# Will this change to a Trainium2 kernel pass its check?

The kernel runs 3 model parts in a row (tinystar, lstm, stablelm) on the 8 cores of one Trainium2 chip. It is written with Tile and Bass and kept as a source tree under src/, which a build step joins into one file. The check builds it, runs it in the instruction-level simulator with the race detector on, and compares the outputs with a reference. The source before the change passes.

## The change

~~~diff
--- a/src/common/stream.py
+++ b/src/common/stream.py
@@ -15,7 +15,7 @@
         self.core, self.items, self.next, self.slot, self.count = core, list(items), 0, 0, 0
         self.landed = [core.tc.alloc_semaphore(f"landed{i}") for i in range(SEMAPHORES)]
         self.tiles, self.marks, self.gate, self.sections = {}, {}, None, []
-    def open(self, name, marks):
+    def open(self, name, marks=(None, None)):
         self.marks[name], self.marks[name + "+"] = marks
     def start(self, name):
         while name not in self.tiles:
@@ -33,7 +33,7 @@
         item, core = self.items[self.next], self.core
         self.next += 1
         if isinstance(item, Gate):
-            self.gate = self.marks[item.name]
+            self.gate = self.marks[item.name] or self.gate
             return
         if item.spot is None:
             spot, at = "ring", self.slot % SLOTS * SLOT
--- a/src/late.py
+++ b/src/late.py
@@ -1,8 +1,8 @@
 from src.stablelm.layer import Attention
 from src.tinystar import handover
 LATE = """
-    d0 r0 d1 k2  r1 p0 d2 k1  s r2 d3 k1 b1 b1  r3 b3 b1 b1 k2 b1 o d4 p2 r4 k4 d5 p3 r5 k3 b1  b1 p4 b1 b1
-    b1 d6 m6 y b2 p5  d7 r7 p6 v c b1 p7
+    d0 r0 k2 d1  r1 p0 d2 k1  s r2 d3 k2 b1 k2 b1  r3 b3 b1 b1 d4 b1 o k2 p2 r4 k2 d5 b1  b1 p3 b1 b1
+    r5 d6 p4 b1 m6 y d7 b2 p5  r7 p6 v c b1 p7
 """
 def late_layers(core, lstm, keys, angles, y0, outs):
     attention = kept = last = None
--- a/src/loads.py
+++ b/src/loads.py
@@ -12,17 +12,14 @@
     kv1, q1, o1, up1, down1 = tinystar.loads(ins, 1)
     return [
         kv0, q0,
-        Gate("kv0"), o0, *up0, *down0,
-        Gate("h0"), kv1, q1, o1,
-        Gate("sums0"), up1[0],
-        Gate("kv1"), up1[1], *down1, w_in, w_back, keys[0],
-        Gate("h1"), *keys[1:4],
-        Gate("xt"), lstm_o, *keys[4:6], sq,
-        Gate("state0"), sk,
-        Gate("state1"), keys[6],
-        Gate("state2"), sv, *keys[7:9],
-        Gate("state3"), *keys[9:12],
-        Gate("state4"), *keys[12:], *values[0:2],
-        Gate("state5"), so, *values[2:],
+        Gate("kv0"), o0, *up0, *down0, *keys[0:2],
+        Gate("h0"), kv1, q1, *keys[2:4],
+        Gate("sums0"), o1, keys[4],
+        Gate("kv1"), *up1, *down1, w_in,
+        Gate("h1"), w_back, keys[5],
+        Gate("sums1"), lstm_o,
+        Gate("xt"), *keys[6:8], sq, sk, sv, *keys[8:], *values[0:2], so,
+        Gate("qkv"), *values[2:8],
+        Gate("scores0"), *values[8:],
     ]
 
--- a/src/lstm/layer.py
+++ b/src/lstm/layer.py
@@ -33,8 +33,6 @@
         self.gates[t].recur(self.states[t], self.w_back)
         self.cell, mine = self.gates[t].close(self.cell, self.gate_bias)
         self.states[t + 1] = following.share(mine)
-        if t > 4:
-            self.core.stream.run_ahead(20)
     def project(self, t):
         part, place = self.input.part_of(t)
         if place == 0:
--- a/src/lstm/plan.py
+++ b/src/lstm/plan.py
@@ -5,6 +5,7 @@
     ("step", 3456),
     ("y1_mine", 2048),
     ("y1", 4096),
+    ("y0t", 1408),
 ]
 WEIGHTS = {"w_in": 46080, "w_back": 54272, "lstm_o": 62464}
 BANKS = {"gates": (0, 1, 3), "rows": (3, 1, 1)}
--- a/src/schedule.py
+++ b/src/schedule.py
@@ -41,6 +41,7 @@
                 first.append(lstm_weights.turn_gate_biases(core, "up"))
             elif norm == "a1":
                 core.stable_gains.turn("total")
+                keys.turn_groups(1, "SS")
             elif norm == "m1":
                 keys.turn_groups(1, "SS")
         x, lstm_input = tinystar.run(core, x, load_rest, idle)
@@ -48,7 +49,8 @@
         lstm_input.send_first(y0)
         keys.role = "late"
         core.nc.scalar.preload_act_table(ACT.Exp)
-        keys.turn_groups(2)
+        core.stream.run_ahead(30)
+        keys.turn_groups(3)
         core.warm(6, "rows")
         late_layers(core, Lstm(core, *first, late[1], lstm_input), keys, late[2], y0, outs)
 
--- a/src/stablelm/layer.py
+++ b/src/stablelm/layer.py
@@ -35,6 +35,8 @@
         project.rotated(core, bank[:, i, :], angles, qk[:, i, :, :], name)
     value = arena.bank("odd", [P, MINE], F32, name="sv_bank")
     project.project(core, h, "v", value[:])
+    core.stream.open("qkv")
+    core.stream.run_ahead(20)
     yield
     project.turned_queries(core, qk[:, 0, :, :], queries)
     yield
--- a/src/stablelm/scores.py
+++ b/src/stablelm/scores.py
@@ -34,6 +34,8 @@
     out = core.arena.tile("scores", [P, SEQS, 4], F32, name="scores")
     for half in range(SEQS // HALF):
         score_half(core, keys, queries, out, half)
+        core.stream.open(f"scores{half}")
+        core.stream.run_ahead(20)
         yield
     return out
 
--- a/src/tinystar/attend.py
+++ b/src/tinystar/attend.py
@@ -105,6 +105,8 @@
                     self.spread_tops(after)
                 self.weights(after, first)
             self.gather_values(b, j)
+            if n > max(TOPS):
+                self.core.warm(1, "wide", turn=n)
             if j == 0 and n:
                 self.turn(blocks[n - 1][0])
             if j == 2 * b + 1:
--- a/src/tinystar/output.py
+++ b/src/tinystar/output.py
@@ -4,7 +4,7 @@
 HALVES = columns(WIDTH, WIDTH // 2)
 def attention_output(core, i, x, mix):
     w, nc = core.stream.get(f"o{i}"), core.nc
-    core.warm(6, "total")
+    core.warm(4, "total")
     for turn, (lo, hi) in enumerate(HALVES):
         bank = core.arena.bank("queries", [P, WIDTH // 2], F32, turn=turn, name=f"o{i}_bank{turn}")
         pairs = [(mix[:, k, :], w[:, k, lo:hi]) for k in range(PAIRS)]
--- a/src/tinystar/plan.py
+++ b/src/tinystar/plan.py
@@ -14,7 +14,7 @@
     ("wkv", 1536),
 ]
 IN_RING = [("h_in", 1536), ("partial", 3072), ("partial_in", 3072)]
-SHARED = {"const_raw": "hid", "kv": "mixed", "x_first": "mix", "gains_rows": "x", "y0t": "hid"}
+SHARED = {"const_raw": "hid", "kv": "mixed", "x_first": "mix", "gains_rows": "x"}
 BANKS = {
     "wide": (0, 2, 2),
     "queries": (0, 1, 2),
~~~

## Review

The diff gives y0t a line of its own in src/lstm/plan.py, drops its sharing with hid in src/tinystar/plan.py, and rewrites the gates of src/loads.py. This read of src/common/stream.py, changed by the first hunk, is to show how a Gate, its marks and the semaphores govern each load.

~~~text
$ cat -n src/common/stream.py | sed -n '1,80p'
1	from src.common.order import wait_for
2	from src.common.ring import SLOT, SLOTS
3	from src.common.types import BF16
4	SEMAPHORES = 12
5	IN_FLIGHT = 4
6	RUN = 4608
7	class Load:
8	    def __init__(self, name, shape, parts, spot=None, at=0, run=RUN):
9	        self.name, self.shape, self.parts, self.spot, self.at, self.run = name, shape, parts, spot, at, run
10	class Gate:
11	    def __init__(self, name):
12	        self.name = name
13	class Stream:
14	    def __init__(self, core, items):
15	        self.core, self.items, self.next, self.slot, self.count = core, list(items), 0, 0, 0
16	        self.landed = [core.tc.alloc_semaphore(f"landed{i}") for i in range(SEMAPHORES)]
17	        self.tiles, self.marks, self.gate, self.sections = {}, {}, None, []
18	    def open(self, name, marks):
19	        self.marks[name], self.marks[name + "+"] = marks
20	    def start(self, name):
21	        while name not in self.tiles:
22	            self._step()
23	    def run_ahead(self, count):
24	        for _ in range(count):
25	            if self.next == len(self.items) or (isinstance(self.items[self.next], Gate) and self.items[self.next].name not in self.marks):
26	                return
27	            self._step()
28	    def get(self, name, ahead=4):
29	        self.start(name)
30	        self.run_ahead(ahead)
31	        return self.tiles[name]
32	    def _step(self):
33	        item, core = self.items[self.next], self.core
34	        self.next += 1
35	        if isinstance(item, Gate):
36	            self.gate = self.marks[item.name]
37	            return
38	        if item.spot is None:
39	            spot, at = "ring", self.slot % SLOTS * SLOT
40	            self.slot += 1
41	        else:
42	            spot, at = item.spot, item.at
43	        tile = core.arena.tile(spot, item.shape, BF16, at=at, name=f"w_{item.name}")
44	        landed = self.landed[self.count % SEMAPHORES]
45	        self.count += 1
46	        done = {(landed, 16 * len(item.parts)): [tile[:]]}
47	        with core.tc.tile_critical(name=f"load_{item.name}", done=done) as section:
48	            for pick, source in item.parts:
49	                core.nc.sync.dma_start(out=pick(tile), in_=source, max_dma_last_dim=item.run).then_inc(landed, 16)
50	        if self.gate is not None:
51	            wait_for(core.tc, section, self.gate.ins.name, "bulk loads wait for the exchange")
52	        self.sections.append(section)
53	        if len(self.sections) > IN_FLIGHT:
54	            wait_for(core.tc, section, self.sections[-1 - IN_FLIGHT].name, "an exchange queues behind loads in flight")
55	        self.tiles[item.name] = tile
56	def whole(tile):
57	    return tile[:]
~~~

Lines 35 to 37 replace the gate by the named mark, and with a None mark the changed code keeps the previous gate; line 36 raises a KeyError if a load is forced past an unopened name. This grep, from the method names in stream.py, is to list openers and consumers.

~~~text
$ grep -rnE 'stream\.|\.arena\.tile\(|y0t|Gate\(|run_ahead|arena\.ring|SHARED' src
src/tinystar/handover.py:7:    y0 = core.arena.tile("y0", [P, WIDTH], BF16, name="y0")
src/tinystar/handover.py:15:            self.tiles.append(core.arena.tile("xt", [P, 8, KT, n], BF16, at=at, name=f"xt{first}"))
src/tinystar/handover.py:22:        bank = arena.bank("narrow", [P, KT, TOKENS], BF16, turn=0, name="y0t_bank")
src/tinystar/handover.py:26:        first = arena.tile("y0t", [P, KT, hi - lo], BF16, at=0, name="y0t_first")
src/tinystar/handover.py:29:        self.core.stream.open("xt", self.send(0, self.exchange, 0))
src/tinystar/handover.py:30:        rest = arena.tile("y0t", [P, len(PARTS) - 1, KT, STEP], BF16, at=512, name="y0t_rest")
src/tinystar/output.py:6:    w, nc = core.stream.get(f"o{i}"), core.nc
src/tinystar/layer.py:11:    raw = core.arena.tile("x_first", [P, WIDTH], BF16, name="x_first")
src/tinystar/layer.py:27:    raw, x = x, core.arena.tile("x", [P, WIDTH], F32, name="x")
src/tinystar/layer.py:30:        every = core.arena.tile("kv_all", [P, 8, 2 * HEAD], BF16, name=f"kv_all{i}")
src/tinystar/layer.py:44:            core.stream.start("up00")
src/tinystar/project.py:21:    w = core.stream.get(f"kv{i}")
src/tinystar/project.py:29:    core.stream.open(f"kv{i}", exchange.send(mine[:], "R (j m) f -> S (R m) j f", sizes={"m": 16}))
src/tinystar/project.py:32:    w = core.stream.get(f"q{i}")
src/tinystar/plan.py:17:SHARED = {"const_raw": "hid", "kv": "mixed", "x_first": "mix", "gains_rows": "x", "y0t": "hid"}
src/tinystar/ffn.py:10:    h = core.arena.tile("h_in", [P, KT, TOKENS], BF16, name=f"h_in{i}")
src/tinystar/ffn.py:11:    sums = core.arena.tile("partial_in", [P, WIDTH], F32, name=f"partial_in{i}")
src/tinystar/ffn.py:34:    core.stream.open(f"h{i}", exchange.send(h[:], 0))
src/tinystar/ffn.py:36:    ups = [core.stream.get(f"up{i}{j}", ahead=0) for j in range(CHUNKS)]
src/tinystar/ffn.py:37:    downs = [core.stream.get(f"down{i}{j}", ahead=0) for j in range(CHUNKS)]
src/tinystar/ffn.py:38:    core.stream.run_ahead(4)
src/tinystar/ffn.py:45:    core.stream.open(f"sums{i}", exchange.send(partial[:], 1))
src/tinystar/ffn.py:47:    core.stream.run_ahead(4)
src/tinystar/attend.py:9:        self.mix = core.arena.tile("mix", [P, PAIRS, TOKENS], BF16, name=f"mix{i}")
src/tinystar/attend.py:33:            self.negmax[b] = self.core.arena.tile("small", [P, TILES], BF16, at=192 + 32 * b, name=f"max{self.i}{b}")
src/tinystar/attend.py:60:        pt = core.arena.tile("pt", [P, ROWS], BF16, at=768 * (j % 4), name=f"pt{self.i}{b}{j}")
src/tinystar/attend.py:73:        rec = core.arena.tile("small", [P, TILES], F32, at=320 + 32 * (self.closed % 2), name=f"rec{self.i}{b}")
src/tinystar/attend.py:77:        mixed = self.mixed[b] = core.arena.tile("mixed", [P, TILES, HEAD], BF16, at=384 * place, name=f"mixed{self.i}{b}")
src/schedule.py:22:        core.stream.start("q0")
src/common/core.py:13:        self.half = self.arena.tile("fixed", [P, 1], F32, name="half")
src/common/stream.py:23:    def run_ahead(self, count):
src/common/stream.py:30:        self.run_ahead(ahead)
src/common/stream.py:43:        tile = core.arena.tile(spot, item.shape, BF16, at=at, name=f"w_{item.name}")
src/common/plan.py:35:for table in (tinystar.SHARED, stablelm.SHARED):
src/common/vectors.py:5:        self.rows = core.arena.tile(spot + "_rows", [sum(v.shape[0] for _, v in vectors), P * blocks], BF16, name=spot + "_rows")
src/common/vectors.py:10:        self.tile = core.arena.tile(spot, [P, blocks, self.count], F32, name=spot)
src/common/vectors.py:24:        self.tile = core.arena.tile(spot, [1, sum(sizes)], BF16, name=spot)
src/lstm/step.py:24:            core.arena.tile("step", [P, SEQS], F32, at=384 * n, name=f"{name}{t}") for n, name in enumerate(names))
src/lstm/step.py:32:        mine = core.arena.tile("state_mine", [P, SEQS], BF16, at=192 * (t % 2), name=f"mine{t}")
src/lstm/step.py:34:        after = core.arena.tile("cell", [P, SEQS], F32, at=384 * ((t + 1) % 2), name=f"cell{t + 1}")
(83 lines in all)
~~~

The 40 printed lines show openers for kv, h, sums and xt at project.py:29, ffn.py:34 and 45 and handover.py:29; 43 further lines were cut, so the demand order stays open. src/tinystar/handover.py:26 and 30 allocate y0t with offsets 0 and 512. This read of src/common/plan.py, whose line 35 consumes SHARED, is to show which regions overlap.

~~~text
$ cat -n src/common/plan.py | sed -n '1,60p'
1	from src.common.ring import SLOT, SLOTS
2	from src.lstm import plan as lstm
3	from src.stablelm import plan as stablelm
4	from src.tinystar import plan as tinystar
5	SBUF_BYTES = 192 * 1024
6	BANK_BYTES = 2048
7	SPOTS = {}
8	BANKS = tinystar.BANKS | lstm.BANKS | stablelm.BANKS
9	def lay(first, table, limit=SBUF_BYTES):
10	    for name, size in table:
11	        assert name not in SPOTS and first % 32 == 0, name
12	        SPOTS[name] = (first, size)
13	        first += size
14	    assert first <= limit, f"{table[-1][0]} ends at {first}, {first - limit} bytes too far"
15	    return first
16	RING = lay(0, [
17	    ("fixed", 32),
18	    ("consts", 2688),
19	    ("gains", 384),
20	    ("stable_gains", 128),
21	    ("angles", 32),
22	    ("rows_late", 2560),
23	    ("small", 1024),
24	    *lstm.FIXED,
25	    *stablelm.FIXED,
26	])
27	KEYS = lay(RING, [("ring", SLOT * (SLOTS + 1))])
28	WORK = lay(KEYS, [("keys", 65536)])
29	lay(RING + SLOT * SLOTS, tinystar.IN_RING, KEYS)
30	lay(WORK, tinystar.WORK)
31	lay(WORK, lstm.WORK + stablelm.WORK)
32	GAP = RING + stablelm.GAP
33	lay(GAP, stablelm.EARLY, GAP + stablelm.GAP_BYTES)
34	lay(GAP, stablelm.LATE, GAP + stablelm.GAP_BYTES)
35	for table in (tinystar.SHARED, stablelm.SHARED):
36	    for spot, owner in table.items():
37	        SPOTS[spot] = SPOTS[owner]
~~~

Lines 30 and 31 of src/common/plan.py overlay the work of tinystar with that of lstm and stablelm, lines 33 and 34 overlay stablelm's EARLY and LATE at GAP, and the keys region ends at WORK; the line of y0t is in the lstm table, whose heading is unseen. This grep of the plan tables is to show each offset from WORK.

~~~text
$ grep -rnE '^    \("[a-z]|^    \*|^(WORK|FIXED|GAP|GAP_BYTES|EARLY|IN_RING|WEIGHTS|SLOTS?|SHARED|RING|BANKS|[A-Z]+_AT) *=|^(import|LATE = \[)' src
src/tinystar/plan.py:1:WORK = [
src/tinystar/plan.py:2:    ("kt", 4096),
src/tinystar/plan.py:3:    ("vo", 2048),
src/tinystar/plan.py:4:    ("qt", 3072),
src/tinystar/plan.py:5:    ("x", 3072),
src/tinystar/plan.py:6:    ("xn", 1536),
src/tinystar/plan.py:7:    ("h", 1536),
src/tinystar/plan.py:8:    ("kv_all", 2048),
src/tinystar/plan.py:9:    ("pt", 3072),
src/tinystar/plan.py:10:    ("mix", 1536),
src/tinystar/plan.py:11:    ("mixed", 768),
src/tinystar/plan.py:12:    ("hid", 6144),
src/tinystar/plan.py:13:    ("rows", 9728),
src/tinystar/plan.py:14:    ("wkv", 1536),
src/tinystar/plan.py:16:IN_RING = [("h_in", 1536), ("partial", 3072), ("partial_in", 3072)]
src/tinystar/plan.py:17:SHARED = {"const_raw": "hid", "kv": "mixed", "x_first": "mix", "gains_rows": "x", "y0t": "hid"}
src/tinystar/plan.py:18:BANKS = {
src/common/consts.py:1:import numpy as np
src/common/consts.py:5:ONES_AT = 2304
src/common/plan.py:8:BANKS = tinystar.BANKS | lstm.BANKS | stablelm.BANKS
src/common/plan.py:16:RING = lay(0, [
src/common/plan.py:17:    ("fixed", 32),
src/common/plan.py:18:    ("consts", 2688),
src/common/plan.py:19:    ("gains", 384),
src/common/plan.py:20:    ("stable_gains", 128),
src/common/plan.py:21:    ("angles", 32),
src/common/plan.py:22:    ("rows_late", 2560),
src/common/plan.py:23:    ("small", 1024),
src/common/plan.py:24:    *lstm.FIXED,
src/common/plan.py:25:    *stablelm.FIXED,
src/common/plan.py:28:WORK = lay(KEYS, [("keys", 65536)])
src/common/plan.py:32:GAP = RING + stablelm.GAP
src/common/ring.py:1:SLOT = 9216
src/common/ring.py:2:SLOTS = 7
src/lstm/output.py:5:EARLY = 2
src/lstm/plan.py:1:FIXED = [("state", 3072), ("cell", 768), ("state_mine", 384), ("h0", 2048), ("c0", 256), ("lstm_b_o", 256), ("gate_bias", 32)]
src/lstm/plan.py:2:WORK = [
src/lstm/plan.py:3:    ("xt", 9216),
src/lstm/plan.py:4:    ("x_mine", 1536),
src/lstm/plan.py:5:    ("step", 3456),
(75 lines in all)
~~~

For tinystar the rows give mix 20480 to 22016 after WORK; for lstm, 9216 + 1536 + 3456 + 2048 + 4096 puts y0t at 20352, end 21760, so y0t crosses the end of pt and most of mix, and the stablelm table moves by 1408. This read of src/tinystar/handover.py, from its y0t lines, is to show: does y0t_rest at offset 512 fit in 1408 bytes, and who reads it?

~~~text
$ cat -n src/tinystar/handover.py | sed -n '1,60p'
1	from src.common.exchange import Exchange, store_on_first
2	from src.common.types import BF16, P
3	from src.tinystar.config import KT, TOKENS, WIDTH
4	FIRST, STEP = 32, 12
5	PARTS = [(0, 2), *((t, t + 1) for t in range(2, 8))]
6	def round_output(core, x):
7	    y0 = core.arena.tile("y0", [P, WIDTH], BF16, name="y0")
8	    core.nc.vector.tensor_copy(y0[:], x[:])
9	    return y0
10	class Input:
11	    def __init__(self, core):
12	        self.core, self.tiles, self.packed, at = core, [], [], 0
13	        for first, stop in PARTS:
14	            n = STEP * (stop - first)
15	            self.tiles.append(core.arena.tile("xt", [P, 8, KT, n], BF16, at=at, name=f"xt{first}"))
16	            at += 16 * KT * n
17	        self.exchange = Exchange(core, [self.out(0)])
18	    def out(self, part):
19	        return self.tiles[part][:].rearrange("p r k m -> p r (k m)")
20	    def send_first(self, y0):
21	        arena, nc, at = self.core.arena, self.core.nc, 0
22	        bank = arena.bank("narrow", [P, KT, TOKENS], BF16, turn=0, name="y0t_bank")
23	        for k in range(KT):
24	            nc.tensor.transpose(bank[:, k, :], y0[:, k * P : (k + 1) * P], self.core.consts.eye[:])
25	        lo, hi = FIRST, FIRST + STEP * PARTS[0][1]
26	        first = arena.tile("y0t", [P, KT, hi - lo], BF16, at=0, name="y0t_first")
27	        nc.vector.tensor_copy(first[:], bank[:, :, lo:hi])
28	        self.packed = [first[:].rearrange("p k m -> p (k m)")]
29	        self.core.stream.open("xt", self.send(0, self.exchange, 0))
30	        rest = arena.tile("y0t", [P, len(PARTS) - 1, KT, STEP], BF16, at=512, name="y0t_rest")
31	        nc.vector.tensor_copy(rest[:], bank[:, :, hi:].rearrange("p k (t m) -> p t k m", m=STEP))
32	        self.packed += [rest[:, i].rearrange("p k m -> p (k m)") for i in range(len(PARTS) - 1)]
33	    def send(self, part, exchange, place):
34	        return exchange.send(self.packed[part], "R p f -> S p R f", part=place)
35	    def part_of(self, t):
36	        return next((i, t - first) for i, (first, stop) in enumerate(PARTS) if t < stop)
37	    def at(self, t, k):
38	        part, place = self.part_of(t)
39	        return self.tiles[part][:, :, k % KT, STEP * place : STEP * (place + 1)]
40	def send_output(core, y0):
41	    rows = core.nc.dram_tensor("y0_first", [8 * P, WIDTH], BF16)
42	    slots = rows[:, :].rearrange("(m c) d -> c m d", c=8)
43	    Exchange(core, firsts=[(rows[:, :], lambda rank: slots[rank])]).send_to_first({0: y0[:]})
44	    return rows
45	def store_output(core, rows, out):
46	    store_on_first(core, core.nc.sync, out[:, :], rows[:, :])
~~~

Line 26 at 0 and line 30 at 512 need KT: mix, 1536 bytes, suggests 6, likely; then 512 + 6 * 6 * 12 * 2 is 1376, within 1408. packed at line 32 keeps y0t_rest alive for later sends, whose caller is unprinted. The grep left the stablelm rows cut. This read of src/stablelm/plan.py, imported at common/plan.py:3, asks: what follows y0t and shifts by 1408, and where do the values spots lie?

~~~text
$ cat -n src/stablelm/plan.py | sed -n '1,50p'
1	FIXED = [("stable_gains_rows", 2048)]
2	WORK = [
3	    ("y0", 1536),
4	    ("values", 8192),
5	    ("sx", 2048),
6	    ("query_blocks", 2048),
7	    ("v_new", 512),
8	    ("scores", 2048),
9	    ("top", 256),
10	    ("spread_max", 512),
11	]
12	SHARED = {"weight_sums": "smix_all", "y2_mine": "v_new", "smix": "spread_max"}
13	WEIGHTS = {"sk": 0, "sv": 8192, "so": 16384, "sq": 64512}
14	GAP, GAP_BYTES = 24576, 20480
15	EARLY = [
16	    ("sxn", 2048),
17	    ("sh", 4096),
18	    ("qk", 1024),
19	    ("turning", 1024),
20	    ("product", 1024),
21	    ("angles_cast", 64),
22	]
23	LATE = [
24	    ("shifted", 2048),
25	    ("weight_blocks", 4096),
26	    ("new_diagonal", 1024),
27	    ("srec", 2048),
28	    ("smix_half", 2048),
29	    ("smix_all", 4096),
30	    ("y2", 4096),
31	]
32	BANKS = {"late": (5, 1, 2), "qk": (7, 1, 1), "odd": (4, 1, 1)}
33	def values_spot(group):
34	    if group < 2:
35	        return "values", 4096 * group
36	    if group < 4:
37	        return "ring", WEIGHTS["sq"] + 4096 * (group - 2)
38	    return ("ring", 4096 * (group - 4)) if group < 8 else ("keys", 4096 * (group - 8))
~~~

From WORK, y0t ends at 21760, y0 at 23296, values at 31488, spread_max at 38912. So values misses y0t now but crosses hid (22784 to 28928) and rows (28928 to 38656), and groups from 8 on lie in keys. Hazards: values 1 over rows, values from 8 over unread keys, the warm bank wide, blocked queues. This grep asks: who allocates or fetches these tiles?

~~~text
$ grep -rnE '"(rows|keys|values|wide|hid|wkv)"|turn_groups|def warm|def wait_for|f"(k|key|keys|v|values)\{|values_spot|class Keys|def tile|def bank|s\[qkvo\]"|get\("s' src
src/main.py:21:def tile_stack_tinystar_lstm_stablelm_kernel(tc, ins, outs):
src/tinystar/layer.py:28:    core.warm(26, "wide")
src/tinystar/project.py:33:    banks = [arena.bank("wide", [P, 3, TOKENS], F32, turn=j, name=f"q{i}_bank{j}") for j in range(2)]
src/tinystar/plan.py:12:    ("hid", 6144),
src/tinystar/plan.py:13:    ("rows", 9728),
src/tinystar/plan.py:14:    ("wkv", 1536),
src/tinystar/plan.py:17:SHARED = {"const_raw": "hid", "kv": "mixed", "x_first": "mix", "gains_rows": "x", "y0t": "hid"}
src/tinystar/plan.py:19:    "wide": (0, 2, 2),
src/tinystar/weights.py:12:    ], spot="wkv")
src/tinystar/ffn.py:35:    own, other = (arena.tile("hid", [P, BLOCKS, TOKENS], BF16, at=3072 * n, name=f"hid{i}{n}") for n in range(2))
src/tinystar/attend.py:12:    def bank(self, role, shape, dtype, name):
src/tinystar/attend.py:36:        bank = self.bank("wide", [P, 8, P], F32, f"s{b}{t}")
src/schedule.py:27:        core.rows = Rows(core, "rows", tinystar_weights.row_vectors(ins), core.nc.scalar)
src/schedule.py:45:                keys.turn_groups(1, "SS")
src/schedule.py:51:        keys.turn_groups(2)
src/schedule.py:52:        core.warm(6, "rows")
src/common/arena.py:8:    def tile(self, spot, shape, dtype, at=0, name=None):
src/common/arena.py:14:    def bank(self, role, shape, dtype, turn=0, name=None):
src/common/core.py:17:    def warm(self, n, role, turn=0):
src/common/core.py:21:    def warm_on(self, moving, n, role):
src/common/order.py:3:def wait_for(tc, later, earlier, reason):
src/common/consts.py:46:def tile_split():
src/common/plan.py:28:WORK = lay(KEYS, [("keys", 65536)])
src/lstm/output.py:18:    bank = core.arena.bank("rows", [SEQS, P], F32, name=f"y1_{t}_bank")
src/lstm/output.py:25:    exchange = Exchange(core, [rows[:].rearrange("s r t u -> s r (t u)")], stream="rows")
src/lstm/output.py:28:    core.stream.open("rows", exchange.send(flat, "R (c j) f -> S (j c) R f", sizes={"c": 8}))
src/lstm/plan.py:10:BANKS = {"gates": (0, 1, 3), "rows": (3, 1, 1)}
src/late.py:25:            keys.turn_groups(int(value), "SS" if attention else "VS")
src/stablelm/mix.py:20:    values = {g: core.stream.get(f"values{g}", ahead=0) for g in groups}
src/stablelm/output.py:14:    w, bank = core.stream.get("so"), core.arena.bank("late", [P, MINE], F32, name="y2_bank")
src/stablelm/plan.py:4:    ("values", 8192),
src/stablelm/plan.py:33:def values_spot(group):
src/stablelm/plan.py:35:        return "values", 4096 * group
src/stablelm/plan.py:38:    return ("ring", 4096 * (group - 4)) if group < 8 else ("keys", 4096 * (group - 8))
src/stablelm/cache.py:4:from src.stablelm.plan import values_spot
src/stablelm/cache.py:11:    return Load(f"keys{g}", [P, GROUP_SEQS, 2, P], [(flat, group(ins["stablelm_k_past"], g))], "keys", 4096 * g)
src/stablelm/cache.py:13:    return Load(f"values{g}", [P, GROUP_SEQS, 2, P], [(flat, group(ins["stablelm_v_past"], g))], *values_spot(g))
src/stablelm/cache.py:14:class Keys:
src/stablelm/cache.py:19:        tile = core.stream.get(f"keys{g}", ahead=1)
src/stablelm/cache.py:28:    def turn_groups(self, n, engines="VS"):
~~~

The list shows rows fetched at schedule.py:27, values placed by values_spot through cache.py:13, keys taken at cache.py:19 with ahead=1, wide banks at project.py:33 and attend.py:36; the caller that sends each later packed y0t part was not shown. src/lstm/layer.py, whose run_ahead line the diff removes, is next: when are the later y0t parts sent, and what order do project and recur need?

~~~text
$ cat -n src/lstm/layer.py | sed -n '1,75p'
1	from src.common.exchange import store_on_first
2	from src.common.types import BF16, P
3	from src.lstm.config import KT, SEQS, STEPS
4	from src.lstm.output import EARLY, OwnInputs, project_rows, rows_on_first, share_rows, store_early_rows
5	from src.lstm.step import Gates, NextState
6	from src.lstm.weights import merge_repeated_inputs
7	class Lstm:
8	    def __init__(self, core, state, cell, gate_bias, output_bias, lstm_input):
9	        self.core, self.input, self.cell, self.gate_bias, self.output_bias = core, lstm_input, cell, gate_bias, output_bias
10	        self.states = {0: state}
11	        stream = core.stream
12	        self.w_in, self.w_back, self.w_o = stream.get("w_in"), stream.get("w_back"), stream.get("lstm_o")
13	        merge_repeated_inputs(core, self.w_in)
14	        self.own = OwnInputs(core, lstm_input)
15	        self.rows = core.arena.tile("y1_mine", [SEQS, STEPS, P], BF16, name="y1_mine")
16	        self.gates, self.early, self.sent, self.last = {}, None, [], None
17	    def drive(self, t):
18	        self.gates[t] = Gates(self.core, t)
19	        self.gates[t].drive(self.input, self.w_in)
20	    def step(self, t):
21	        ahead = t + 1 if t + 2 < STEPS else 0
22	        following = NextState(self.core, t, [self.input.out(ahead)] if ahead else [], exchange=self.last)
23	        self._step(t, following)
24	        if ahead:
25	            self.core.stream.open(f"state{t}", self.input.send(ahead, following.exchange, 1))
26	    def step_with_last_exchange(self, t, outs, firsts):
27	        last = self.core.arena.tile("xt", [P, KT, SEQS], BF16, name="last_state")
28	        following = NextState(self.core, t, [*outs, last[:]], firsts)
29	        self._step(t, following)
30	        self.last = last, following.exchange
31	        return following.exchange
32	    def _step(self, t, following):
33	        self.gates[t].recur(self.states[t], self.w_back)
34	        self.cell, mine = self.gates[t].close(self.cell, self.gate_bias)
35	        self.states[t + 1] = following.share(mine)
36	        if t > 4:
37	            self.core.stream.run_ahead(20)
38	    def project(self, t):
39	        part, place = self.input.part_of(t)
40	        if place == 0:
41	            self.own.order(part)
42	        project_rows(self.core, t, self.own.tile, self.states[t + 1], self.w_o, self.output_bias, self.rows[:, t, :])
43	    def share(self):
44	        self.early = share_rows(self.core, self.rows[:, 0:EARLY, :], lambda: self.project(EARLY - 1))
45	    def open_rows(self, first, stop):
46	        rows, slots = rows_on_first(self.core, first, stop)
47	        self.sent.append((first, stop, rows))
48	        return slots
49	    def store(self, out):
50	        first, stop, rows = self.sent.pop(0)
51	        store_on_first(self.core, self.core.nc.sync, out[SEQS * first : SEQS * stop, :], rows[:, :])
52	    def store_early(self, out):
53	        store_early_rows(self.core, self.early, out)
~~~

Lines 20 to 25 send part t + 1 from y0t_rest inside step t, through t = 5, so y0t stays live there; lines 38 to 42 show project reading states[t + 1]. The order in late.py is still to be compared. The diff also warms bank wide inside attend.py, whose line 36 allocates the same role. This read asks: can that warm bank replace scores still to be read?

~~~text
$ cat -n src/tinystar/attend.py | sed -n '1,80p'
1	from src.common.consts import LEFT
2	from src.common.types import ACT, ALU, BF16, F32, P, XY
3	from src.tinystar.config import BLOCK_ROWS, BLOCK_TOKENS, HEAD, PAIRS, PHASE_TOKENS, ROWS, SCALE, TILES, TOKENS
4	ORDER = (2, 3, 1, 0)
5	TOPS = {-1: (3, 0), 1: (3, 1), 3: (3, 2), 6: (1, 0), 7: (1, 1), 8: (1, 2), 9: (0, 0), 10: (0, 1), 11: (0, 2)}
6	class Attention:
7	    def __init__(self, core, i, qt, kt):
8	        self.core, self.i, self.qt, (self.kt1, self.kt2), self.vo = core, i, qt, kt, None
9	        self.mix = core.arena.tile("mix", [P, PAIRS, TOKENS], BF16, name=f"mix{i}")
10	        self.narrow = self.wide = self.closed = 0
11	        self.pt, self.total, self.mixed, self.negmax = {}, {}, {}, {}
12	    def bank(self, role, shape, dtype, name):
13	        turn = getattr(self, role)
14	        setattr(self, role, turn + 1)
15	        return self.core.arena.bank(role, shape, dtype, turn=turn, name=f"{name}_{self.i}")
16	    def take(self, every):
17	        core, nc = self.core, self.core.nc
18	        self.vo = core.vo
19	        for half in range(2):
20	            bank = self.bank("narrow", [HEAD, 4, P], BF16, f"kt{half}")
21	            for j in range(4):
22	                nc.tensor.transpose(bank[:, j, :], every[:, 4 * half + j, 0:HEAD], core.consts.eye[:])
23	            blocks = slice(4 * half, 4 * half + 4)
24	            (nc.scalar.copy if half else nc.vector.tensor_copy)(self.kt1[0:HEAD, blocks, :], bank[:])
25	        nc.gpsimd.tensor_copy(self.kt2[0:HEAD, :, :], self.kt1[0:HEAD, :, :])
26	        nc.gpsimd.tensor_copy(self.vo[:, :, 0:HEAD], every[:, :, HEAD : 2 * HEAD])
27	    def diagonal(self, row, j, n):
28	        lo = LEFT + row - BLOCK_ROWS * j
29	        return self.core.consts.spread[:, lo : lo + n]
30	    def top(self, b, t):
31	        nc, consts = self.core.nc, self.core.consts
32	        if t == 0:
33	            self.negmax[b] = self.core.arena.tile("small", [P, TILES], BF16, at=192 + 32 * b, name=f"max{self.i}{b}")
34	        row = ROWS * b + P * t
35	        last = (row + P - 1) // BLOCK_ROWS
36	        bank = self.bank("wide", [P, 8, P], F32, f"s{b}{t}")
37	        for lo in range(0, last + 1, 4):
38	            hi = min(lo + 4, last + 1)
39	            masked = [j for j in range(lo, hi) if row < BLOCK_ROWS * (j + 1)]
40	            nc.tensor.matmul(bank[:, lo:hi, :], self.qt[:, row : row + P], self.kt1[:, lo:hi, :], start=True, stop=not masked)
41	            for j in masked:
42	                nc.tensor.matmul(bank[:, j, :], self.diagonal(row, j, P), consts.step[:], start=False, stop=j == masked[-1])
43	        nc.vector.tensor_reduce(self.negmax[b][:, t : t + 1], bank[:, 0 : last + 1, :], XY, ALU.max, negate=True)
44	    def spread_tops(self, b):
45	        core, nc = self.core, self.core.nc
46	        turned = self.bank("narrow", [TILES, P], BF16, f"maxt{b}")
47	        nc.tensor.transpose(turned[:], self.negmax[b][:], core.consts.eye[:])
48	        out = self.qt[HEAD : HEAD + 3, ROWS * b : ROWS * (b + 1)].rearrange("t (u r) -> t u r", u=TILES)
49	        source = turned[:].unsqueeze(1).to_broadcast([TILES, TILES, P])
50	        nc.vector.tensor_tensor(out, source, core.consts.split[:].rearrange("t (u r) -> t u r", u=TILES), ALU.mult)
51	    def weights(self, b, j):
52	        core, nc = self.core, self.core.nc
53	        first = P if j == 2 * b + 1 else 0
54	        n, row = ROWS - first, ROWS * b + first
55	        bank = self.bank("narrow", [P, ROWS], F32, f"t{b}{j}")
56	        masked = max(0, min(BLOCK_ROWS * (j + 1) - row, n))
57	        nc.tensor.matmul(bank[:, 0:n], self.kt2[:, j, :], self.qt[:, row : row + n], start=True, stop=not masked)
58	        if masked:
59	            nc.tensor.matmul(bank[:, 0:masked], core.consts.step[:], self.diagonal(row, j, masked), start=False, stop=True)
60	        pt = core.arena.tile("pt", [P, ROWS], BF16, at=768 * (j % 4), name=f"pt{self.i}{b}{j}")
61	        nc.scalar.activation(pt[:, first:ROWS], bank[:, 0:n], ACT.Exp, scale=SCALE)
62	        self.pt[j] = pt
63	    def gather_values(self, b, j):
64	        core, nc = self.core, self.core.nc
65	        if j == 0:
66	            self.total[b] = core.arena.bank("total", [P, TILES, HEAD + 1], F32, name=f"o{self.i}{b}")
67	        for t in range(1 if j == 2 * b + 1 else 0, TILES):
68	            last = 2 * b if t == 0 else 2 * b + 1
69	            nc.tensor.matmul(self.total[b][:, t, :], self.pt[j][:, P * t : P * (t + 1)], self.vo[:, j, 0 : HEAD + 1],
70	                             start=j == 0 and t == 0, stop=j == last, skip_group_check=True)
71	    def close(self, b):
72	        core, nc, total = self.core, self.core.nc, self.total[b]
73	        rec = core.arena.tile("small", [P, TILES], F32, at=320 + 32 * (self.closed % 2), name=f"rec{self.i}{b}")
74	        nc.vector.reciprocal(rec[:], total[:, :, HEAD])
75	        place = self.closed % 2
76	        self.closed += 1
77	        mixed = self.mixed[b] = core.arena.tile("mixed", [P, TILES, HEAD], BF16, at=384 * place, name=f"mixed{self.i}{b}")
78	        wide = rec[:].unsqueeze(2).to_broadcast([P, TILES, HEAD])
79	        nc.vector.tensor_tensor(mixed[:], total[:, :, 0:HEAD], wide, ALU.mult)
80	    def turn(self, b):
~~~

Line 5 ends the tops at n = 11, and line 43 reduces each wide bank in the same top call that line 36 allocates it, so the warm from n = 12 on comes after those reads in program order. The diff opens scores0 in src/stablelm/scores.py and lists values from 8 on, which src/stablelm/plan.py places in keys at 4096 * (group - 8), behind that gate. This read asks: which key groups does half 0 finish?

~~~text
$ cat -n src/stablelm/scores.py | sed -n '1,60p'
1	from src.common.pipe import pipe
2	from src.common.types import F32, P
3	from src.stablelm.config import GROUP_SEQS, HEADS, SEQS
4	CHUNK, HALF = 32, 64
5	def quadrant(ap, h):
6	    return ap[32 * h : 32 * (h + 1)]
7	def score_half(core, keys, queries, out, half):
8	    arena, nc = core.arena, core.nc
9	    firsts = [HALF * half + CHUNK * n for n in range(HALF // CHUNK)]
10	    banks = [arena.bank("late", [P, CHUNK, 2, 2, HEADS], F32, turn=n, name=f"scores{b}") for n, b in enumerate(firsts)]
11	    with pipe(core, f"scores{half}") as body:
12	        for first, bank in zip(firsts, banks):
13	            for b in range(first, first + CHUNK):
14	                for a in range(2):
15	                    moving = queries[:, :, :, :, b].rearrange("p s i j -> p (s i j)")
16	                    stationary = keys.tiles[b // GROUP_SEQS][:, b % GROUP_SEQS, a, :]
17	                    target = bank[:, b - first, a, :, :].rearrange("p s h -> p (s h)")
18	                    last = nc.tensor.matmul(target, stationary, moving, start=True, stop=True)
19	            scored = body.step("tensor", last)
20	            body.finished("tensor", *keys.tiles[first // GROUP_SEQS : (first + CHUNK) // GROUP_SEQS])
21	            for engine in ("vector", "scalar"):
22	                body.wait(engine, "tensor", scored)
23	            for h in range(HEADS):
24	                source = quadrant(bank[:], h)[:, :, :, :, h].rearrange("p b a s -> p b (a s)")
25	                target = quadrant(out[:, first : first + CHUNK, :], h)
26	                if h % 2:
27	                    body.step("scalar", nc.scalar.copy(target, source))
28	                else:
29	                    body.step("vector", nc.vector.tensor_copy(target, source))
30	        body.finished("tensor", queries)
31	        body.finished("vector", out, *banks)
32	        body.finished("scalar", out, *banks)
33	def scores(core, keys, queries):
34	    out = core.arena.tile("scores", [P, SEQS, 4], F32, name="scores")
35	    for half in range(SEQS // HALF):
36	        score_half(core, keys, queries, out, half)
37	        yield
38	    return out
~~~

Half 0 reads sequences 0 to 63; with 4096 bytes a key group and shape [P, GROUP_SEQS, 2, P] in BF16 from cache.py:11, GROUP_SEQS is 8, so groups 0 to 7 are finished. Line 16 also needs each group turned before it. The diff reorders LATE; this read of src/late.py asks: do k, d, r, p, m and b keep their order of dependence?

~~~text
$ cat -n src/late.py | sed -n '1,60p'
1	from src.stablelm.layer import Attention
2	from src.tinystar import handover
3	LATE = """
4	    d0 r0 d1 k2  r1 p0 d2 k1  s r2 d3 k1 b1 b1  r3 b3 b1 b1 k2 b1 o d4 p2 r4 k4 d5 p3 r5 k3 b1  b1 p4 b1 b1
5	    b1 d6 m6 y b2 p5  d7 r7 p6 v c b1 p7
6	"""
7	def late_layers(core, lstm, keys, angles, y0, outs):
8	    attention = kept = last = None
9	    for piece in LATE.split():
10	        kind, _, value = piece[0], None, piece[1:]
11	        if kind == "d":
12	            lstm.drive(int(value))
13	        elif kind == "r":
14	            lstm.step(int(value))
15	        elif kind == "m":
16	            everywhere, firsts = attention.open_outs()
17	            firsts = [lstm.open_rows(2, 5), lstm.open_rows(5, 8), *firsts]
18	            attention.exchange = last = lstm.step_with_last_exchange(int(value), everywhere, firsts)
19	        elif kind == "p":
20	            lstm.project(int(value))
21	        elif kind == "s":
22	            lstm.share()
23	            attention = Attention(core, keys, angles, lstm.early)
24	        elif kind == "k":
25	            keys.turn_groups(int(value), "SS" if attention else "VS")
26	        elif kind == "b":
27	            attention.emit(int(value))
28	        elif kind == "w":
29	            core.warm(int(value), "odd")
30	        elif kind == "o":
31	            kept = handover.send_output(core, y0)
32	        elif kind == "c":
33	            lstm.store_early(outs[1])
34	            handover.store_output(core, kept, outs[0])
35	        elif kind == "y":
36	            last.send_to_first({0: lstm.rows[:, 2:5, :]})
37	        elif kind == "v":
38	            lstm.store(outs[1])
39	    last.send_to_first({1: lstm.rows[:, 5:8, :], 2: attention.mine[:]})
40	    attention.store(outs[2])
41	    lstm.store(outs[1])
~~~

The order holds: d(t + 2) follows r(t), p0 to p5 precede r2 to r7 (m6 counting as r6), y follows p4, and turned groups stand at 10 before the first b and 16 before the ninth. The diff also turns keys at norm a1 and in other portions, through cache.py. This read asks: which banks, tiles and counts does a portion use, and can its size matter?

~~~text
$ cat -n src/stablelm/cache.py | sed -n '1,60p'
1	from src.common.stream import Load
2	from src.common.types import BF16, P
3	from src.stablelm.config import GROUP_SEQS
4	from src.stablelm.plan import values_spot
5	def group(cache, g):
6	    view = cache[:, :, :, :].rearrange("b h (sh sl) e -> (h sh) b (sl e)", sl=4)
7	    return view[:, g * GROUP_SEQS : (g + 1) * GROUP_SEQS, :]
8	def flat(tile):
9	    return tile[:].rearrange("p b a n -> p b (a n)")
10	def key_load(ins, g):
11	    return Load(f"keys{g}", [P, GROUP_SEQS, 2, P], [(flat, group(ins["stablelm_k_past"], g))], "keys", 4096 * g)
12	def value_load(ins, g):
13	    return Load(f"values{g}", [P, GROUP_SEQS, 2, P], [(flat, group(ins["stablelm_v_past"], g))], *values_spot(g))
14	class Keys:
15	    def __init__(self, core, role):
16	        self.core, self.tiles, self.role = core, [], role
17	    def turn(self, engines="VS"):
18	        core, nc, g = self.core, self.core.nc, len(self.tiles)
19	        tile = core.stream.get(f"keys{g}", ahead=1)
20	        self.tiles.append(tile)
21	        for half in range(2):
22	            bank = core.arena.bank(self.role, [P, 4, 2, P], BF16, turn=half, name=f"keys_bank{g}{half}")
23	            for b in range(4):
24	                for a in range(2):
25	                    nc.tensor.transpose(bank[:, b, a, :], tile[:, 4 * half + b, a, :], core.consts.eye[:])
26	            copy = nc.vector.tensor_copy if engines[half] == "V" else nc.scalar.copy
27	            copy(tile[:, 4 * half : 4 * half + 4, :, :], bank[:])
28	    def turn_groups(self, n, engines="VS"):
29	        for _ in range(n):
30	            self.turn(engines)
~~~

The last lines show each portion as single groups, turned in place through two half banks; line 23 gives 4 sequences a half, hence GROUP_SEQS 8. Layout, drive order and key coverage work out. Open are the rows readers, the arena's handling of overlaps and the queue behind the sync loads. Does the changed kernel pass?

## Verdict

1. The change issues key and value loads earlier, moves y0t, adds gates without marks and reorders LATE. 2. y0t: from WORK it lies at 20352 to 21760; y0t_rest ends at 512 + 864 = 1376 of 1408 (KT 6, likely). handover.py:26-32 and lstm/layer.py:25 keep it alive through step 5; values now lies at 23296 to 31488, clear of it. The old place in hid, from 22784, would have met values. The table ends at 38912, below tinystar's 40192. 3. Gates without marks: stream.py:36, as changed, keeps the xt mark for values 2 to 7, which reuse sq, sk and sv after the projections. 4. Values 8 to 15 take keys 0 to 7; scores.py:9-20 reads those groups in half 0, before scores0 opens, and half 1 reads 8 to 15. 5. LATE: each d(t + 2) follows r(t), p0 to p5 precede r2 to r7 with m6 as r6, p4 precedes y; 10 groups precede the first b, 16 the ninth. 6. Warm on wide follows the last top, n = 11, reduced at attend.py:43. 7. Open: late readers of rows under values 1, overlap handling in arena.py, and sends queued behind sync loads. The queue weighs most, yet loads are emitted after their predecessors' readers where read, so no cycle is likely. Outcome: passes.

Forecast: passes.

## The check

~~~text
tile_stack_tinystar_lstm_stablelm.py: 44 modules, 1553 lines
Relative error of output 0 in the simulator: 4.515e-03
Relative error of output 1 in the simulator: 4.834e-03
Relative error of output 2 in the simulator: 5.906e-03
1 passed
~~~

## What the pass rests on

The changed kernel passed. The new place of y0t keeps values 0 and 1 off the bytes of y0t_rest, from which steps 0 to 5 still send, by lstm/layer.py:25. How arena.py treats overlapping spots was left open. This read of src/common/arena.py asks: how is a new tile over bytes of a still used tile placed?

~~~text
$ cat -n src/common/arena.py | sed -n '1,40p'
1	from src.common.plan import BANKS, BANK_BYTES, SPOTS
2	class Arena:
3	    def __init__(self, stack, tc):
4	        self.tc = tc
5	        self.sbuf = stack.enter_context(tc.sbuf_pool(name="arena", bufs=1))
6	        self.psum = stack.enter_context(tc.psum_pool(name="banks", bufs=1))
7	        self.count = 0
8	    def tile(self, spot, shape, dtype, at=0, name=None):
9	        first, size = SPOTS[spot]
10	        need = _free_bytes(shape, dtype)
11	        assert at + need <= size, f"{spot}: {at} + {need} bytes do not fit in {size}"
12	        self.count += 1
13	        return self.sbuf.tile(shape, dtype, name=name or f"{spot}_{self.count}", offset=first + at)
14	    def bank(self, role, shape, dtype, turn=0, name=None):
15	        first, width, slots = BANKS[role]
16	        assert _free_bytes(shape, dtype) <= width * BANK_BYTES, f"{role}: {shape} does not fit in {width} banks"
17	        self.count += 1
18	        bank = first + width * (turn % slots)
19	        return self.psum.tile(shape, dtype, name=name or f"{role}_{self.count}", offset=bank * BANK_BYTES)
20	def _free_bytes(shape, dtype):
21	    size = 4 if "32" in str(dtype) else 2
22	    for n in shape[1:]:
23	        size *= n
24	    return size
~~~

This grep of src/common/exchange.py, imported at lstm/layer.py:1 and handover.py:1, asks: how are the exchange sends issued, and what marks do they return?

~~~text
$ grep -rnE 'nc\.(sync|gpsimd|scalar|vector|tensor)|def |tile_critical|remote|acquire|return|wait_inc' src/common/exchange.py
5:def route(arm, to):
8:    return target.pnc, target.rid, get_dma_mask_from_physical(arm.pa.phys, target.phys)
9:def arriving_on_first():
15:    return total
16:def arriving_from_partner():
19:    return count
21:    def __init__(self, core, outs=(), firsts=(), stream=None):
23:        self.local_inc = core.nc.gpsimd.remote_dma_broadcast_local_sem_inc
29:    def _sent(self):
33:    def send(self, mine, pattern, sizes=None, part=0):
36:        inc = cc.remote_dma_broadcast_einops(out, mine, remote_sem=recv, repeat=pattern, sizes=sizes, local_sem=local)
37:        sent = cc.wait_inc(local, self.local_inc, acquire_for_writing=[mine])
38:        arrived = cc.wait_inc(recv, inc, acquire=[out])
40:        return sent, arrived
41:    def send_to_first(self, parts):
49:                cc.remote_dma(self.firsts[n][1](rank), mine, remote_sem=recv, local_sem=local, **at)
50:                cc.wait_inc(local, bin(mask).count("1"), acquire_for_writing=[mine])
52:                    cc.wait_inc(recv, arriving_on_first(), acquire=[self.firsts[n][0]])
56:    def __init__(self, core, outs):
60:    def send(self, mine, part):
65:            cc.remote_dma(self.outs[part], mine, remote_sem=recv, local_sem=local, pid=pid, routing_id=routing_id, dma_engine_mask=mask)
66:        sent = cc.wait_inc(local, arriving_from_partner(), acquire_for_writing=[mine])
67:        arrived = cc.wait_inc(recv, arriving_from_partner(), acquire=[self.outs[part]])
71:        return sent, arrived
72:def store_on_first(core, engine, out, source):
~~~

arena.py line 13 places each tile at a fixed offset in one pool and leaves overlaps to Tile; exchange.py line 36 sends the bytes by a remote broadcast, and line 37 announces its local count, naming those bytes in acquire_for_writing. This grep of the docs asks: when does a tile with an overlapping offset start, and when does the earlier one count as released?

~~~text
$ grep -rnE 'overlap|released? (when|after|once|at|by)|last (use|access|read)|waits? for .*release|offset=' docs
(library or docs, not printed)
~~~

docs/trainium-docs/programming-models/02-tile.md lines 48 to 61 describe hand placed tiles, which may overlap, with waits added before a first write. This read of those lines asks: is the order taken from the first write or the allocation?

~~~text
$ cat -n docs/trainium-docs/programming-models/02-tile.md | sed -n '46,66p'
(library or docs, not printed)
~~~

Line 48 of 02-tile.md orders the first write on overlapping bytes behind the last use of tiles written earlier there, so a value load over y0t_rest would wait for the send of step 5. Before r5 stand twelve b steps in the new LATE. This grep asks: does the kernel fix program order, and do attention steps before r5 read values?

~~~text
$ grep -rnE 'manual_schedule|priority|^ +yield|yield from|def emit|mix\.|mix\(|mix_half|def attend|scores\(|weights\(core' src
src/schedule.py:19:        stack.enter_context(tc.manual_schedule())
src/common/pipe.py:19:        yield body
src/stablelm/mix.py:14:        mix_half(core, weights, diagonal, v_new, rec, out, half)
src/stablelm/mix.py:15:        yield
src/stablelm/mix.py:17:def mix_half(core, weights, diagonal, v_new, rec, out, half):
src/stablelm/mix.py:22:    second = core.arena.tile("smix_half", [HEAD, HALF, HEADS], F32, at=1024 * half, name=f"smix_half{half}")
src/stablelm/layer.py:12:    def emit(self, n=1):
src/stablelm/layer.py:27:    yield
src/stablelm/layer.py:29:    yield
src/stablelm/layer.py:34:        yield
src/stablelm/layer.py:40:    yield
src/stablelm/layer.py:42:    yield
src/stablelm/layer.py:45:    new = project.new_scores(core, qk)
src/stablelm/layer.py:46:    yield
src/stablelm/layer.py:47:    s = yield from scores(core, keys, queries)
src/stablelm/layer.py:48:    weights, sums = softmax.cleared_weights(core)
src/stablelm/layer.py:50:    yield
src/stablelm/layer.py:52:    yield
src/stablelm/layer.py:54:    softmax.cache_weights(core, s, spread, weights, sums)
src/stablelm/layer.py:55:    diagonal = softmax.new_weights(core, new, negative)
src/stablelm/layer.py:56:    yield
src/stablelm/layer.py:57:    mix = yield from mixing.mixed(core, weights, sums, diagonal, v_new)
src/stablelm/layer.py:59:    yield
src/stablelm/layer.py:61:    yield
src/stablelm/project.py:51:def new_scores(core, qk):
src/stablelm/plan.py:28:    ("smix_half", 2048),
src/stablelm/scores.py:33:def scores(core, keys, queries):
src/stablelm/scores.py:39:        yield
src/stablelm/softmax.py:26:def cleared_weights(core):
src/stablelm/softmax.py:32:def cache_weights(core, s, spread, out, sums):
src/stablelm/softmax.py:42:def new_weights(core, new, negative):
~~~

schedule.py line 19 fixes program order. Counting the yields of layer.py, scores.py and mix.py puts half 0 in step 8 and mix_half likely from step 13, after r5; so values over y0t_rest would likely only wait. The load order in loads.py decides more. Is a kernel with values 8 to 15 ahead of keys 8 to 15 still free of a cycle?

The order in src/loads.py keeps values 8 to 15, which reuse the bytes of keys 0 to 7, behind keys 8 to 15 on nc.sync. Placed ahead of them, values8 waits for the last read of keys0, in score half 0. Keys8 waits behind values8, on the queue and through the IN_FLIGHT chain of stream.py lines 53 and 54. The tensor engine turns keys8 before half 0 in the manual order, so a deadlock at the build should follow.

~~~diff
--- a/src/loads.py
+++ b/src/loads.py
@@ -18,8 +18,8 @@
         Gate("kv1"), *up1, *down1, w_in,
         Gate("h1"), w_back, keys[5],
         Gate("sums1"), lstm_o,
-        Gate("xt"), *keys[6:8], sq, sk, sv, *keys[8:], *values[0:2], so,
+        Gate("xt"), *keys[6:8], sq, sk, sv, *values[8:], *keys[8:], *values[0:2], so,
         Gate("qkv"), *values[2:8],
-        Gate("scores0"), *values[8:],
+        Gate("scores0"),
     ]
 
~~~

Deadlock: Tile's scheduler likely stops the build with values8 waiting for the release of keys0, while the transposes of keys8 wait for a load queued behind values8.

~~~text
tile_stack_tinystar_lstm_stablelm.py: 44 modules, 1553 lines
E   concourse.bass_interp.DeadlockException: Deadlock detected!
E   Tile w_values8_2409 (needed by I-5681, InstRemoteWaitInc from src/common/stream.py:47) is waiting for a slot of tag 'offset=89440 bytes=4096 bufs=1 align_bytes=32' of pool 'arena' (bufs=1); all of that tag's slots are held by w_keys0_657.
E   If the tiles on a line above must be live at the same time, raise bufs= for their tag or give some of them another tag.
E   If tiles on the same bytes must be live at the same time, give one of them other bytes, for example with offset= or a larger ring window.
Core 0 deadlocked waiting for tile slot w_values8_2409 (space=SB, bytes=524288, tag=Some("offset=89440 bytes=4096 bufs=1 align_bytes=32_arena_95")) in I-5681
(cores stuck: [0]; every core's waits and its program are in check.log)
1 failed
~~~

## Why

In src/loads.py the changed kernel lists values 8 to 15 after keys 8 to 15, behind Gate("scores0"). By values_spot in src/stablelm/plan.py and by src/stablelm/cache.py, these values take the bytes of keys 0 to 7, which score half 0 reads. That version passed. With these values listed ahead of keys 8 to 15, the build stopped: w_values8 waited for a slot held by w_keys0. The likely cycle, not printed in full: keys8 is loaded behind values8 and turned before score half 0, whose reads of keys0 values8 awaits. The try also moved these values from behind scores0 to behind xt, so order and gate are not separated; no run isolates y0t. In these runs, values on key bytes held when listed after all keys and failed ahead of keys 8 to 15.

Read before the verdict: src/common/stream.py:1-80, src/common/plan.py:1-60, src/tinystar/handover.py:1-60, src/stablelm/plan.py:1-50, src/lstm/layer.py:1-75, src/tinystar/attend.py:1-80, src/stablelm/scores.py:1-60, src/late.py:1-60, src/stablelm/cache.py:1-60.
